# Will this change to a Trainium2 kernel pass its check?

The kernel runs 3 model parts in a row (glmedge, zamba, falcon3) on the 8 cores of one Trainium2 chip. It is written with Tile and Bass and kept as a source tree under src/, which a build step joins into one file. The check builds it, runs it in the instruction-level simulator with the race detector on, and compares the outputs with a reference. The source before the change passes.

## The change

~~~diff
--- a/src/common/arena.py
+++ b/src/common/arena.py
@@ -21,8 +21,11 @@
         return self.tensors[name]
 class Bank:
     def __init__(self, k, name, handle):
-        self.k, self.name = k, name
+        self.k, self.name, self.handle = k, name, handle
         self.f32, self.bf = handle[:], handle[:].bitcast(BF)
+    def resume(self):
+        self.k.now.used.setdefault(self.name, self.handle[:])
+        return self
     def free(self, *marks):
         self.k.last(self.name, *marks)
         self.k.held.discard(self.name)
--- a/src/common/ctx.py
+++ b/src/common/ctx.py
@@ -8,7 +8,7 @@
         engines = (nc.tensor, nc.scalar, nc.vector, nc.gpsimd)
         self.lanes = [Lane(tc, eng, name) for eng, name in zip(engines, ("pe", "act", "dve", "pool"))]
         self.pe, self.act, self.dve, self.pool = self.lanes
-        self.sp, self.now, self.held, self.qkv = nc.sync, None, set(), {}
+        self.sp, self.now, self.held, self.qkv, self.acc = nc.sync, None, set(), {}, None
         self.arena = Arena(nc, stack)
         self.stream = Stream(self)
         self.mm = Ring(self, self.arena.banks[0:4])
--- a/src/common/lanes.py
+++ b/src/common/lanes.py
@@ -31,7 +31,10 @@
             span = self.spans.setdefault(name, {})
             span.update((i, lane.count) for i, lane in enumerate(self.k.lanes) if lane.count > before[i])
     def ends_of(self, name):
-        return self.ends.get(name) or [(self.k.lanes[i], count) for i, count in self.spans[name].items()]
+        if name in self.ends:
+            return self.ends[name]
+        span = self.spans.get(name) or {i: lane.count for i, lane in enumerate(self.k.lanes) if lane.count}
+        return [(self.k.lanes[i], count) for i, count in span.items()]
 @contextmanager
 def section(k, name):
     for lane in k.lanes:
--- /dev/null
+++ b/src/common/warm.py
@@ -0,0 +1,7 @@
+def warm(k, n):
+    bank, taps = k.mm.hold(k.pe), k.t("cbias")
+    wide = taps[:].unsqueeze(1).broadcast_to([128, 4, 128])
+    for _ in range(n):
+        mm = k.pe.matmul(bank.f32.rearrange("p (a b) -> p a b", a=4), lhsT=k.t("ident")[:], rhs=wide, start=True, stop=True)
+    bank.free(k.pe.tick(mm))
+
--- a/src/glmedge/ffn.py
+++ b/src/glmedge/ffn.py
@@ -4,17 +4,18 @@
 def stats(k, b):
     r = k.t(f"r2{b}")[:, 0:1]
     k.now.post(f"r2{b}", norms.gathered(k, r, k.t(f"x1g{b}")[:, :, 256:258], c.D, c.EPS))
-def half(k, b, n):
-    t, now, r = k.t, k.now, k.t(f"r2{b}")[:, 0:1]
-    sil, part = t(f"sil{n}"), t(f"hid{b % 2}")[:, 384 * n : 384 * n + 384]
-    gate, full = product(k, b, f"wg{n}")
+def gate(k, b, n):
+    now, bank, full = k.now, *product(k, b, f"wg{n}")
     k.act.wait(full, *now.get(f"r2{b}"), *now.get(f"sil{n} read"))
-    ready = k.act.tick(k.act.activation(sil[:], gate.f32[:, 0:384], ACTF.Silu, scale=r))
-    gate.free(ready)
-    up, full = product(k, b, f"wu{n}")
-    k.dve.wait(full, ready, *now.get(f"hid{b % 2}{n} read"))
-    ready = k.dve.tick(k.dve.scalar_tensor_tensor(part, up.f32[:, 0:384], r, sil[:], ALU.mult, ALU.mult))
-    up.free(ready)
+    ready = k.act.tick(k.act.activation(k.t(f"sil{n}")[:], bank.f32[:, 0:384], ACTF.Silu, scale=k.t(f"r2{b}")[:, 0:1]))
+    bank.free(ready)
+    now.post(f"sil{n}", ready)
+def up(k, b, n):
+    now, bank, full = k.now, *product(k, b, f"wu{n}")
+    part = k.t(f"hid{b % 2}")[:, 384 * n : 384 * n + 384]
+    k.dve.wait(full, *now.get(f"sil{n}"), *now.get(f"r2{b}"), *now.get(f"hid{b % 2}{n} read"))
+    ready = k.dve.tick(k.dve.scalar_tensor_tensor(part, bank.f32[:, 0:384], k.t(f"r2{b}")[:, 0:1], k.t(f"sil{n}")[:], ALU.mult, ALU.mult))
+    bank.free(ready)
     now.post(f"sil{n} read", ready)
     now.post(f"hid{b % 2}{n}", ready)
     k.last(f"x1g{b}", full, *now.get(f"r2{b}"))
--- a/src/glmedge/qkv.py
+++ b/src/glmedge/qkv.py
@@ -9,10 +9,9 @@
         mm = k.pe.matmul(k.qkv[b].f32, lhsT=hT[:, 8 * h + ch, :], rhs=w[:, ch, :], start=h == ch == 0, stop=h == 1 and ch == 7)
     full = k.pe.tick(mm)
     k.last(f"wqkv{h}", full)
-    if h:
-        split(k, b, k.qkv[b], full)
-def split(k, b, bank, full):
-    t = k.t
+    k.now.post(f"qkv{b}", full)
+def split(k, b):
+    t, bank, full = k.t, k.qkv[b], k.now.get(f"qkv{b}")[0]
     r = t(f"r1{b}")[:, 0:1]
     heads, qkb = bank.f32[:, 0:384].rearrange("p (h e) -> p h e", h=3), t(f"qkb{b % 2}")
     k.act.wait(full, *k.now.get(f"r1{b}"), *k.now.get("rot0 read"))
--- a/src/schedule.py
+++ b/src/schedule.py
@@ -50,69 +50,74 @@
             do(enter.stats, b)
             do(qkv.products, b, 0)
         do(qkv.products, 0, 1)
+        do(qkv.split, 0)
         do(qkv.products, 1, 1)
         do(qkv.columns, 0)
         do(attend.scores, 0)
+        do(qkv.split, 1)
         do(attend.weigh, 0)
         do(qkv.products, 2, 1)
+        do(attend.turn, 0)
         do(qkv.columns, 1)
-        do(attend.turn, 0)
+        do(attend.mix, 0)
         do(attend.scores, 1)
-        do(attend.mix, 0)
+        do(qkv.split, 2)
         do(attend.weigh, 1)
         do(qkv.columns, 2)
+        do(attend.turn, 1)
         do(attend.scores, 2)
-        do(attend.turn, 1)
+        do(attend.mix, 1)
         do(attend.weigh, 2)
-        do(attend.mix, 1)
         do(attend.turn, 2)
         do(attend.mix, 2)
     for b in BLOCKS:
         x.gather(t(f"mixg{b}")[:].rearrange("p r h t -> p r (h t)"), t(f"mixs{b}")[:].rearrange("p h t -> p (h t)"))
     for b in BLOCKS:
         with section(k, f"project{b}") as do:
-            if b == 0:
-                do(project.product, 0)
-            if b < 2:
-                do(project.product, b + 1)
+            do(project.product, b)
             do(project.pack, b)
         x.gather(t(f"x1g{b}")[:], t(f"pay{b}")[:])
     issue("loads3", [k.stream.hold("x1g0"), *load.ffn(k, 1), *load.down(k), *load2.constants(k), *load2.first(k), *load2.gate(k)])
     issue("loads4", [*load3.keys(k, 0), *load3.keys(k, 1)])
     with section(k, "ffn01") as do:
         do(ffn.stats, 0)
-        do(ffn.half, 0, 0)
+        do(ffn.gate, 0, 0)
+        do(ffn.up, 0, 0)
         do(ffn.stats, 1)
-        do(ffn.half, 1, 0)
+        do(ffn.gate, 1, 0)
+        do(ffn.up, 1, 0)
         do(ffn.turn, 0, 0)
-        do(ffn.half, 0, 1)
+        do(ffn.gate, 0, 1)
+        do(ffn.up, 0, 1)
         do(ffn.turn, 1, 0)
-        do(ffn.half, 1, 1)
+        do(ffn.gate, 1, 1)
         do(ffn.turn, 0, 1)
+        do(ffn.up, 1, 1)
         do(down.product, 0)
         do(ffn.turn, 1, 1)
         do(ffn.stats, 2)
-        do(ffn.half, 2, 0)
+        do(ffn.gate, 2, 0)
+        do(ffn.up, 2, 0)
         do(down.product, 1)
         do(ffn.turn, 2, 0)
     for b in (0, 1):
         x.scatter(t(f"recv{b}")[:, :, 0:256], t(f"part{b % 2}")[:, :, 0:256])
     with section(k, "ffn2") as do:
         do(down.leave, 0)
-        do(ffn.half, 2, 1)
+        do(ffn.gate, 2, 1)
         do(down.pack, 0)
+        do(ffn.up, 2, 1)
+    x.gather(t("x1g0")[:], t("pay0")[:])
+    with section(k, "down2") as do:
         do(ffn.turn, 2, 1)
         do(down.product, 2)
         do(down.leave, 1)
         do(down.pack, 1)
-    x.gather(t("x1g0")[:], t("pay0")[:])
     x.scatter(t("recv2")[:, :, 0:256], t("part0")[:, :, 0:256])
     x.gather(t("x1g1")[:], t("pay1")[:])
-    for b in (0, 1):
-        x.rows(0, b, t(f"res2{b}")[:])
     setup.start(k)
     setup3.constants(k)
-    issue("loads5", [*load2.out(k), *load3.constants(k), *load3.products(k), *load3.out(k)])
+    issue("loads5", [k.stream.hold("x1g1"), *load2.out(k), *load3.constants(k), *load3.products(k), *load3.out(k)])
 def layer2(k):
     t, x, issue = k.t, k.exchange, k.stream.issue
     with section(k, "first") as do:
@@ -159,27 +164,29 @@
         do(scan.links, 1, 0)
         do(taps.weigh, 2)
         do(gate.leave, 0)
+        do(inproj.gate, 2)
         do(hand.hand)
     x.gather(t("h3g")[:], t("pay3")[:])
-    x.rows(1, 0, t("res30")[:])
+    for b in (0, 1):
+        x.rows(0, b, t(f"res2{b}")[:])
     with section(k, "products3") as do:
-        do(inproj.gate, 2)
         do(steps.sums, 2)
         do(taps.shift, 2)
-        do(keys.keys, 0)
+        do(scan.mix, 1, 0)
+        do(scan.fades, 1, 1)
+        do(scan.links, 1, 1)
         do(qkv3.products)
     x.gather(t("q3g")[:], t("q3s")[:])
+    x.rows(1, 0, t("res30")[:])
     issue("loads6", [*load3.keys(k, 2), *load3.values(k)])
     setup3.zeros(k)
     with section(k, "ssm1") as do:
-        do(scan.mix, 1, 0)
-        do(scan.fades, 1, 1)
-        do(scan.links, 1, 1)
+        do(scan.mix, 1, 1)
+        do(gate.combine, 1)
         do(taps.columns, 2)
         do(steps.rows, 2)
+        do(keys.keys, 0)
         do(keys.keys, 1)
-        do(scan.mix, 1, 1)
-        do(gate.combine, 1)
         do(scan.fades, 2, 0)
         do(scan.links, 2, 0)
         do(gate.turn, 1)
--- a/src/zamba/gate.py
+++ b/src/zamba/gate.py
@@ -4,8 +4,8 @@
 def combine(k, b):
     t, now, m = k.t, k.now, k.t("m")[:]
     k.dve.wait(*now.get("acc"), *now.get("vskip"), *now.get("m read"))
-    summed = k.dve.tick(k.dve.tensor_tensor(m, now.acc.f32, t("vskip")[:], ALU.add))
-    now.acc.free(summed)
+    summed = k.dve.tick(k.dve.tensor_tensor(m, k.acc.resume().f32, t("vskip")[:], ALU.add))
+    k.acc.free(summed)
     now.post("vskip read", summed)
     k.dve.wait(summed, *now.get(f"sz{b % 2}"))
     gated = k.dve.tick(k.dve.tensor_tensor(m, m, t(f"sz{b % 2}")[:], ALU.mult))
--- a/src/zamba/scan.py
+++ b/src/zamba/scan.py
@@ -36,11 +36,10 @@
 def mix(k, b, r):
     t, now, i = k.t, k.now, ring(b, r)
     mask = t(f"mask{i}")
-    if r == 0:
-        now.acc = k.mm.hold(k.pe)
+    k.acc = k.mm.hold(k.pe) if r == 0 else k.acc.resume()
     k.pe.wait(*now.get(f"mask{i}"), *now.get(f"vdt{r}"))
     for h in range(8):
-        out = now.acc.f32[:, h * 64 : (h + 1) * 64]
+        out = k.acc.f32[:, h * 64 : (h + 1) * 64]
         mm = k.pe.matmul(out, lhsT=mask[:, h, :], rhs=t("vdt")[:, r, h, :], start=r == h == 0, stop=r == b and h == 7)
     full = k.pe.tick(mm)
     now.post(f"mask{i} read", full)
~~~

## Review

The diff moves section boundaries, splits ffn.half into gate and up, makes qkv.split a stage of its own and carries a PSUM bank across sections. The diff changes ends_of and the sections. How do sections, used, ends, spans and the lane counters work in src/common/lanes.py?

~~~text
$ cat -n src/common/lanes.py | sed -n '1,48p'
1	from contextlib import contextmanager
2	class Lane:
3	    def __init__(self, tc, eng, name):
4	        self.eng, self.sem = eng, tc.alloc_semaphore(name)
5	        self.start()
6	    def __getattr__(self, name):
7	        return getattr(self.eng, name)
8	    def start(self):
9	        self.count, self.seen = 0, {}
10	    def tick(self, inst):
11	        inst.then_inc(self.sem, 1)
12	        self.count += 1
13	        return self, self.count
14	    def wait(self, *marks):
15	        for lane, count in filter(None, marks):
16	            if self.seen.get(id(lane), 0) < count:
17	                self.eng.wait_ge(lane.sem, count)
18	                self.seen[id(lane)] = count
19	class Section:
20	    def __init__(self, k):
21	        self.k, self.used, self.ends, self.spans, self.marks = k, {}, {}, {}, {}
22	        self.stage = set()
23	    def post(self, name, *marks):
24	        self.marks[name] = marks
25	    def get(self, name):
26	        return self.marks.get(name, ())
27	    def do(self, stage, *args):
28	        before, self.stage = [lane.count for lane in self.k.lanes], set()
29	        stage(self.k, *args)
30	        for name in self.stage:
31	            span = self.spans.setdefault(name, {})
32	            span.update((i, lane.count) for i, lane in enumerate(self.k.lanes) if lane.count > before[i])
33	    def ends_of(self, name):
34	        return self.ends.get(name) or [(self.k.lanes[i], count) for i, count in self.spans[name].items()]
35	@contextmanager
36	def section(k, name):
37	    for lane in k.lanes:
38	        lane.start()
39	    done, k.now = {}, Section(k)
40	    with k.tc.tile_critical(name=name, done=done):
41	        yield k.now.do
42	        for lane in k.lanes:
43	            if lane.count:
44	                done[lane.sem, lane.count] = []
45	        for tensor, whole in k.now.used.items():
46	            for lane, count in k.now.ends_of(tensor):
47	                done.setdefault((lane.sem, count), []).append(whole)
48	    k.now = None
~~~

Section lines 36 to 48 show lane counters restarted per section and one tile_critical whose done map frees each used tensor at the marks of ends_of. How do t, last, held, Arena and banks fill used, stage and ends in src/common/ctx.py?

~~~text
$ cat -n src/common/ctx.py | sed -n '1,23p'
1	from src.common.arena import Arena, Ring
2	from src.common.lanes import Lane
3	from src.common.stream import Stream
4	class Ctx:
5	    def __init__(self, tc, ins, outs, stack):
6	        nc = tc.nc
7	        self.tc, self.nc, self.ins, self.outs, self.stack = tc, nc, ins, outs, stack
8	        engines = (nc.tensor, nc.scalar, nc.vector, nc.gpsimd)
9	        self.lanes = [Lane(tc, eng, name) for eng, name in zip(engines, ("pe", "act", "dve", "pool"))]
10	        self.pe, self.act, self.dve, self.pool = self.lanes
11	        self.sp, self.now, self.held, self.qkv = nc.sync, None, set(), {}
12	        self.arena = Arena(nc, stack)
13	        self.stream = Stream(self)
14	        self.mm = Ring(self, self.arena.banks[0:4])
15	        self.tr = Ring(self, self.arena.banks[4:6])
16	        self.sm = Ring(self, self.arena.banks[6:8])
17	    def t(self, name):
18	        if self.now:
19	            self.now.used[name] = self.arena[name][:]
20	            self.now.stage.add(name)
21	        return self.arena[name]
22	    def last(self, name, *marks):
23	        self.now.ends[name] = marks
~~~

The section code frees tensors by name at recorded marks. Where does src/common/arena.py place tensors and banks, and what do Bank, Ring and hold record?

~~~text
$ cat -n src/common/arena.py | sed -n '1,40p'
1	from concourse import mybir
2	from src.common.types import BF, F32, P
3	KB = 1024
4	BASE, SIZE = 16512, 212_800
5	class Arena:
6	    def __init__(self, nc, stack):
7	        self.nc, self.tensors, self.spans = nc, {}, {}
8	        left = nc._sbuf_addr_for_side("left")
9	        stack.enter_context(nc.sbuf_tensor("arena", [P, BASE - left + SIZE], mybir.dt.uint8))
10	        self.banks = [nc.alloc_psum_tensor(f"bank{i}", [P, 512], F32) for i in range(8)]
11	    def place(self, name, offset, shape, dtype=BF):
12	        size = 4 if dtype == F32 else 2
13	        for n in shape[1:]:
14	            size *= n
15	        assert offset % 32 == 0 and offset + size <= SIZE, (name, offset, size)
16	        assert name not in self.tensors, name
17	        self.spans[name] = (offset, offset + size)
18	        self.tensors[name] = self.nc.alloc_sbuf_tensor_at(name, list(shape), dtype, offset=BASE + offset)
19	        return self.tensors[name]
20	    def __getitem__(self, name):
21	        return self.tensors[name]
22	class Bank:
23	    def __init__(self, k, name, handle):
24	        self.k, self.name = k, name
25	        self.f32, self.bf = handle[:], handle[:].bitcast(BF)
26	    def free(self, *marks):
27	        self.k.last(self.name, *marks)
28	        self.k.held.discard(self.name)
29	class Ring:
30	    def __init__(self, k, banks):
31	        self.k, self.banks, self.turn = k, banks, 0
32	    def hold(self, lane):
33	        handle = self.banks[self.turn % len(self.banks)]
34	        self.turn += 1
35	        name = handle.name
36	        assert name not in self.k.held, f"{name} is still in use"
37	        self.k.held.add(name)
38	        self.k.now.used[name] = handle[:]
39	        lane.wait(*self.k.now.ends.get(name, ()))
40	        return Bank(self.k, name, handle)
~~~

Context and arena lines show ends overwritten by last, used and stage filled by t (do in src/common/lanes.py makes the spans from stage), and held kept across sections. The schedule decides the order. Which first loads and first sections do lines 1 to 75 of src/schedule.py fix?

~~~text
$ cat -n src/schedule.py | sed -n '1,78p'
1	from src.common import consts
2	from src.common import plan as m
3	from src.common.exchange import Exchange
4	from src.common.lanes import section
5	from src.common.types import BF
6	from src.falcon3 import attend as attend3
7	from src.falcon3 import hand, keys
8	from src.falcon3 import load as load3
9	from src.falcon3 import out as out3
10	from src.falcon3 import plan as plan3
11	from src.falcon3 import qkv as qkv3
12	from src.falcon3 import setup as setup3
13	from src.glmedge import attend, down, enter, ffn, load, project, qkv
14	from src.glmedge import plan as plan1
15	from src.zamba import gate, inproj, scan, setup, steps, taps
16	from src.zamba import load as load2
17	from src.zamba import plan as plan2
18	BLOCKS = range(3)
19	def run(k):
20	    place(k)
21	    with k.tc.manual_schedule():
22	        start(k)
23	        layer1(k)
24	        layer2(k)
25	def place(k):
26	    consts.place(k, m.CONST)
27	    plan1.place(k.arena)
28	    plan2.place(k.arena)
29	    plan3.place(k.arena)
30	    k.y = [[k.nc.dram_tensor(f"y{layer}_{b}", [128, 8, 256], BF)[:] for b in BLOCKS] for layer in range(2)]
31	def start(k):
32	    t = k.t
33	    k.sp_id, k.pool_id, k.dve_id = k.sp.partition_id(), k.pool.partition_id(), k.dve.partition_id()
34	    issue = k.stream.issue
35	    issue("constants", load.constants(k), k.act)
36	    issue("loads1", [*load.block(k, 0), *load.attention(k, 0), *load.block(k, 1), *load.block(k, 2), *load.attention(k, 1)])
37	    issue("loads2", [*load.out(k), *load.residual(k), *load.ffn(k, 0)])
38	    consts.build(k)
39	    qkv.double(k)
40	    for b in BLOCKS:
41	        k.pool.memset(t(f"pay{b}")[:], 0.0)
42	    buffers = [t(f"{name}{b}")[:] for name in ("mixg", "x1g", "recv") for b in BLOCKS] + [t(n)[:] for n in ("h3g", "q3g", "m3g", "y3g")]
43	    k.exchange = Exchange(k, buffers + k.y[0] + k.y[1], 25)
44	def layer1(k):
45	    t, x, issue = k.t, k.exchange, k.stream.issue
46	    with section(k, "attention") as do:
47	        do(consts.columns, 26)
48	        for b in BLOCKS:
49	            do(enter.columns, b)
50	            do(enter.stats, b)
51	            do(qkv.products, b, 0)
52	        do(qkv.products, 0, 1)
53	        do(qkv.products, 1, 1)
54	        do(qkv.columns, 0)
55	        do(attend.scores, 0)
56	        do(attend.weigh, 0)
57	        do(qkv.products, 2, 1)
58	        do(qkv.columns, 1)
59	        do(attend.turn, 0)
60	        do(attend.scores, 1)
61	        do(attend.mix, 0)
62	        do(attend.weigh, 1)
63	        do(qkv.columns, 2)
64	        do(attend.scores, 2)
65	        do(attend.turn, 1)
66	        do(attend.weigh, 2)
67	        do(attend.mix, 1)
68	        do(attend.turn, 2)
69	        do(attend.mix, 2)
70	    for b in BLOCKS:
71	        x.gather(t(f"mixg{b}")[:].rearrange("p r h t -> p r (h t)"), t(f"mixs{b}")[:].rearrange("p h t -> p (h t)"))
72	    for b in BLOCKS:
73	        with section(k, f"project{b}") as do:
74	            if b == 0:
75	                do(project.product, 0)
76	            if b < 2:
77	                do(project.product, b + 1)
78	            do(project.pack, b)
~~~

The first part of src/schedule.py fixes the first loads and the first sections. How do the hand, products3 and ssm1 sections and what follows them stand in lines 159 to 224?

~~~text
$ cat -n src/schedule.py | sed -n '159,224p'
159	        do(scan.links, 1, 0)
160	        do(taps.weigh, 2)
161	        do(gate.leave, 0)
162	        do(hand.hand)
163	    x.gather(t("h3g")[:], t("pay3")[:])
164	    x.rows(1, 0, t("res30")[:])
165	    with section(k, "products3") as do:
166	        do(inproj.gate, 2)
167	        do(steps.sums, 2)
168	        do(taps.shift, 2)
169	        do(keys.keys, 0)
170	        do(qkv3.products)
171	    x.gather(t("q3g")[:], t("q3s")[:])
172	    issue("loads6", [*load3.keys(k, 2), *load3.values(k)])
173	    setup3.zeros(k)
174	    with section(k, "ssm1") as do:
175	        do(scan.mix, 1, 0)
176	        do(scan.fades, 1, 1)
177	        do(scan.links, 1, 1)
178	        do(taps.columns, 2)
179	        do(steps.rows, 2)
180	        do(keys.keys, 1)
181	        do(scan.mix, 1, 1)
182	        do(gate.combine, 1)
183	        do(scan.fades, 2, 0)
184	        do(scan.links, 2, 0)
185	        do(gate.turn, 1)
186	        do(steps.values, 2)
187	        do(gate.out, 1)
188	    x.scatter(t("recv1")[:], t("part1")[:])
189	    issue("loads7", load3.keys(k, 3))
190	    for b in BLOCKS:
191	        x.store(0, b)
192	    with section(k, "scan2") as do:
193	        do(scan.mix, 2, 0)
194	        do(scan.fades, 2, 1)
195	        do(scan.links, 2, 1)
196	        do(qkv3.turned)
197	        do(keys.keys, 2)
198	        do(scan.mix, 2, 1)
199	        do(scan.fades, 2, 2)
200	        do(scan.links, 2, 2)
201	        do(qkv3.columns)
202	        do(keys.keys, 3)
203	        do(scan.mix, 2, 2)
204	        do(gate.combine, 2)
205	        do(attend3.scores)
206	        do(gate.turn, 2)
207	        do(attend3.turn)
208	        do(attend3.mix)
209	    x.gather(t("m3g")[:], t("m3s")[:])
210	    with section(k, "out2") as do:
211	        do(gate.out, 2)
212	        do(gate.leave, 1)
213	    x.scatter(t("recv2")[:], t("part0")[:])
214	    x.rows(1, 1, t("res31")[:])
215	    with section(k, "out3") as do:
216	        do(out3.out)
217	    x.gather(t("y3g")[:], t("y3s")[:])
218	    for b in (0, 1):
219	        x.store(1, b)
220	    k.sp.dma_start(out=k.outs[2].rearrange("i (r f) -> i r f", r=8), in_=t("y3g")[:])
221	    with section(k, "end") as do:
222	        do(gate.leave, 2)
223	    x.rows(1, 2, t("res32")[:])
224	    x.store(1, 2)
~~~

How does src/common/stream.py work in lines 1 to 27?

~~~text
$ cat -n src/common/stream.py | sed -n '1,27p'
1	class Stream:
2	    DEPTH = 16
3	    def __init__(self, k):
4	        self.k, self.turn = k, 0
5	        self.sems = [k.tc.alloc_semaphore(f"load{i}") for i in range(self.DEPTH)]
6	    def issue(self, name, loads, lane=None):
7	        k, done, landed, held = self.k, {}, {}, []
8	        queue = lane.eng if lane else k.sp
9	        with k.nc.allow_non_contiguous_dma(reason="columns of weights and small constants"):
10	            with k.tc.tile_critical(name=name, done=done):
11	                for tensor, place, source in loads:
12	                    if source is None:
13	                        queue.keepalive_nop([queue.lower_ap(place)])
14	                        held.append(k.arena[tensor][:])
15	                        continue
16	                    sem = self.sems[self.turn % self.DEPTH]
17	                    self.turn += 1
18	                    before = landed.get(id(sem), 0)
19	                    if before:
20	                        queue.wait_ge(sem, before)
21	                    queue.dma_start(out=place, in_=source).then_inc(sem, 16)
22	                    landed[id(sem)] = before + 16
23	                    done.setdefault((sem, before + 16), []).extend([k.arena[tensor][:], *held])
24	                    held = []
25	    def hold(self, tensor):
26	        place = self.k.arena[tensor][:]
27	        return tensor, place, None
~~~

Open hazards: accumulator bank carried over, mask, vdt, sil and hid waits, PSUM rings. How does src/zamba/scan.py order bank, masks and vdt?

~~~text
$ cat -n src/zamba/scan.py | sed -n '1,47p'
1	from src.common.types import ACTF, ALU, P
2	def ring(b, r):
3	    return (b * (b + 1) // 2 + r) % 2
4	def fades(k, b, r):
5	    t, now, runT, i = k.t, k.now, k.t("runT"), ring(b, r)
6	    fade = t(f"fade{i}")
7	    k.pe.wait(*now.get(f"runT{b}"))
8	    for q in range(2):
9	        bank = k.sm.hold(k.pe)
10	        heads = bank.f32.rearrange("p (h t) -> p h t", h=4)
11	        for h in range(4):
12	            pick = lambda name: t(name)[:, 4 * q + h : 4 * q + h + 1].broadcast_to([72, P])
13	            k.pe.matmul(heads[:, h, :], lhsT=pick("sel"), rhs=runT[:, b, :], start=h == 0, stop=False)
14	            mm = k.pe.matmul(heads[:, h, :], lhsT=runT[:, r, :], rhs=pick("nsel"), start=False, stop=r < b and h == 3)
15	        if r == b:
16	            later = t("fbias")[:].unsqueeze(1).broadcast_to([P, 4, P])
17	            mm = k.pe.matmul(heads, lhsT=t("ident")[:], rhs=later, start=False, stop=True)
18	        full = k.pe.tick(mm)
19	        k.act.wait(full, *now.get(f"fade{i} read"))
20	        ready = k.act.tick(k.act.activation(fade[:, 4 * q : 4 * q + 4, :], heads, ACTF.Exp))
21	        bank.free(ready)
22	    now.post(f"fade{i}", ready)
23	def links(k, b, r):
24	    t, now, i, bank = k.t, k.now, ring(b, r), k.tr.hold(k.pe)
25	    k.pe.wait(*now.get(f"pgT{b}"))
26	    full = k.pe.tick(k.pe.matmul(bank.f32[:, 0:P], lhsT=t("pgT")[:, 0, r, :], rhs=t("pgT")[:, 1, b, :], start=True, stop=True))
27	    k.act.wait(full, *now.get("link read"))
28	    ready = k.act.tick(k.act.copy(t("link")[:], bank.f32[:, 0:P]))
29	    bank.free(ready)
30	    k.dve.wait(ready, *now.get(f"fade{i}"), *now.get(f"mask{i} read"))
31	    both = t("link")[:].unsqueeze(1).broadcast_to([P, 8, P])
32	    ready = k.dve.tick(k.dve.tensor_tensor(t(f"mask{i}")[:], t(f"fade{i}")[:], both, ALU.mult))
33	    now.post("link read", ready)
34	    now.post(f"fade{i} read", ready)
35	    now.post(f"mask{i}", ready)
36	def mix(k, b, r):
37	    t, now, i = k.t, k.now, ring(b, r)
38	    mask = t(f"mask{i}")
39	    if r == 0:
40	        now.acc = k.mm.hold(k.pe)
41	    k.pe.wait(*now.get(f"mask{i}"), *now.get(f"vdt{r}"))
42	    for h in range(8):
43	        out = now.acc.f32[:, h * 64 : (h + 1) * 64]
44	        mm = k.pe.matmul(out, lhsT=mask[:, h, :], rhs=t("vdt")[:, r, h, :], start=r == h == 0, stop=r == b and h == 7)
45	    full = k.pe.tick(mm)
46	    now.post(f"mask{i} read", full)
47	    now.post("acc", full)
~~~

Lines 36 to 47 show mix(1,0) taking an mm bank and, in its own code, waiting on marks of its section; by lines 2 and 3, ring(1,0)=1 and ring(1,1)=0. How does src/zamba/gate.py read and free that bank?

~~~text
$ cat -n src/zamba/gate.py | sed -n '1,41p'
1	from src.common import norms, partial, payload
2	from src.common.types import ALU, F32, P
3	from src.zamba import config as c
4	def combine(k, b):
5	    t, now, m = k.t, k.now, k.t("m")[:]
6	    k.dve.wait(*now.get("acc"), *now.get("vskip"), *now.get("m read"))
7	    summed = k.dve.tick(k.dve.tensor_tensor(m, now.acc.f32, t("vskip")[:], ALU.add))
8	    now.acc.free(summed)
9	    now.post("vskip read", summed)
10	    k.dve.wait(summed, *now.get(f"sz{b % 2}"))
11	    gated = k.dve.tick(k.dve.tensor_tensor(m, m, t(f"sz{b % 2}")[:], ALU.mult))
12	    now.post(f"sz{b % 2} read", gated)
13	    k.pool.wait(gated, *now.get("mb read"))
14	    half = k.pool.tick(k.pool.tensor_copy(t("mb")[:], m))
15	    square = norms.squares(k, t("ss4")[:, 0:1], m, gated, *now.get("ss read"))
16	    now.post("m read", half, square)
17	    now.post("ss", square)
18	    now.post("mb", half)
19	def turn(k, b):
20	    t, now = k.t, k.now
21	    read, ready = payload.flip(k, t("mT")[:], t("mb")[:], t("gains")[:, 22:26], *now.get("mb"), *now.get("mT read"))
22	    now.post("mb read", read)
23	    now.post("mT", ready)
24	def out(k, b):
25	    t, now, name = k.t, k.now, f"part{b % 2}"
26	    full, ends = partial.product(k, name, t("mT"), "wo2", c.OCH, *now.get("mT"))
27	    now.post("mT read", full)
28	    k.dve.wait(*now.get("ss"))
29	    stat = k.dve.tick(k.dve.tensor_copy(t(name)[:, :, 256:258].bitcast(F32), t("ss4")[:, 0:1].unsqueeze(1).broadcast_to([P, 8, 1])))
30	    now.post("ss read", stat)
31	    k.last(name, *ends, stat)
32	def leave(k, b):
33	    t, recv = k.t, k.t(f"recv{b}")
34	    r = t(f"r4{b}")[:, 0:1]
35	    factor = norms.gathered(k, r, recv[:, :, 256:258], c.INNER, c.EPS)
36	    bank, full = partial.total_pe(k, recv)
37	    k.last(f"recv{b}", full, factor)
38	    k.dve.wait(full, factor)
39	    ready = k.dve.tick(k.dve.scalar_tensor_tensor(t(f"res3{b}")[:], bank.f32[:, 0:256], r, t(f"res2{b}")[:], ALU.mult, ALU.add))
40	    bank.free(ready)
41	    k.now.post(f"res3{b}", ready)
~~~

Lines 4 to 9 show combine waiting for acc, reading the bank on DVE and freeing it; line 39 shows leave reading res2b. Whether the mm ring meets the held bank depends on holds in between. How do half and turn in src/glmedge/ffn.py guard sil and hid?

~~~text
$ cat -n src/glmedge/ffn.py | sed -n '1,40p'
1	from src.common import norms
2	from src.common.types import ACTF, ALU, P
3	from src.glmedge import config as c
4	def stats(k, b):
5	    r = k.t(f"r2{b}")[:, 0:1]
6	    k.now.post(f"r2{b}", norms.gathered(k, r, k.t(f"x1g{b}")[:, :, 256:258], c.D, c.EPS))
7	def half(k, b, n):
8	    t, now, r = k.t, k.now, k.t(f"r2{b}")[:, 0:1]
9	    sil, part = t(f"sil{n}"), t(f"hid{b % 2}")[:, 384 * n : 384 * n + 384]
10	    gate, full = product(k, b, f"wg{n}")
11	    k.act.wait(full, *now.get(f"r2{b}"), *now.get(f"sil{n} read"))
12	    ready = k.act.tick(k.act.activation(sil[:], gate.f32[:, 0:384], ACTF.Silu, scale=r))
13	    gate.free(ready)
14	    up, full = product(k, b, f"wu{n}")
15	    k.dve.wait(full, ready, *now.get(f"hid{b % 2}{n} read"))
16	    ready = k.dve.tick(k.dve.scalar_tensor_tensor(part, up.f32[:, 0:384], r, sil[:], ALU.mult, ALU.mult))
17	    up.free(ready)
18	    now.post(f"sil{n} read", ready)
19	    now.post(f"hid{b % 2}{n}", ready)
20	    k.last(f"x1g{b}", full, *now.get(f"r2{b}"))
21	def product(k, b, name):
22	    x, w, bank = k.t(f"x1g{b}"), k.t(name), k.mm.hold(k.pe)
23	    for ch in range(c.CHUNKS):
24	        j = ch % 2 * P
25	        mm = k.pe.matmul(bank.f32[:, 0:384], lhsT=x[:, ch // 2, j : j + P], rhs=w[:, ch, :], start=ch == 0, stop=ch == c.CHUNKS - 1)
26	    full = k.pe.tick(mm)
27	    k.last(name, full)
28	    return bank, full
29	def turn(k, b, n):
30	    now, bank, hid = k.now, k.tr.hold(k.pe), k.t(f"hid{b % 2}")
31	    k.pe.wait(*now.get(f"hid{b % 2}{n}"))
32	    for i in range(3):
33	        first = 384 * n + i * P
34	        flip = k.pe.transpose(bank.bf[:, i * P : (i + 1) * P], hid[:, first : first + P], k.t("ident")[:])
35	    full = k.pe.tick(flip)
36	    now.post(f"hid{b % 2}{n} read", full)
37	    k.act.wait(full, *now.get(f"hidT{b % 2} read"))
38	    ready = k.act.tick(k.act.copy(k.t(f"hidT{b % 2}")[:, 3 * n : 3 * n + 3, :], bank.bf[:, 0:384].rearrange("p (i t) -> p i t", t=P)))
39	    bank.free(ready)
40	    now.post(f"hidT{b % 2}{n}", ready)
~~~

In lines 7 to 40, up waits for sil and the hid read. A sharper hazard appeared: keys.keys(0) moves from products3 behind loads6, which loads keys 2. Which buffer does src/falcon3/load.py fill for keys 0 and 2?

~~~text
$ cat -n src/falcon3/load.py | sed -n '1,15p'
1	from src.common.loads import rows
2	from src.falcon3 import config as c
3	def constants(k):
4	    for name in ("cos", "sin"):
5	        yield f"{name}3", k.t(f"{name}3")[:], k.ins[f"falcon3_{name}"][0, :].partition_broadcast(c.SEQ)
6	def keys(k, piece):
7	    past = k.ins["falcon3_k_past"][4 * piece : 4 * piece + 4, 0]
8	    yield f"kc{piece % 2}", k.t(f"kc{piece % 2}")[:], past.rearrange("b (p j) e -> p b j e", j=2)
9	def products(k):
10	    for first, wide, name in ((0, 256, "q"), (256, 128, "k"), (384, 128, "v")):
11	        yield "w3", k.t("w3")[:, :, first : first + wide], rows(k.ins[f"falcon3_w_{name}"])
12	def out(k):
13	    yield "wo3", k.t("wo3")[:], rows(k.ins["falcon3_w_o"])
14	def values(k):
15	    yield "vc", k.t("vc")[:], k.ins["falcon3_v_past"][:, 0].rearrange("b (p j) e -> p b j e", j=2)
~~~

Lines 6 to 8 send pieces 0 and 2 both to kc0, so loads6 with keys 2, which the change leaves ahead of ssm1, would reload kc0 before keys.keys(0). Which kc buffer does src/falcon3/keys.py read for piece 0, and what does it write?

~~~text
$ cat -n src/falcon3/keys.py | sed -n '1,18p'
1	from src.common.types import P
2	def keys(k, piece):
3	    kc, kT, marks = k.t(f"kc{piece % 2}"), k.t(f"kT{piece // 2}"), []
4	    for pair in range(2):
5	        bank = k.tr.hold(k.pe)
6	        for b in range(2):
7	            for e in range(2):
8	                for j in range(2):
9	                    at = ((b * 2 + e) * 2 + j) * P
10	                    flip = k.pe.transpose(bank.bf[:, at : at + P], kc[:, 2 * pair + b, j, e * P : (e + 1) * P], k.t("ident")[:])
11	        full = k.pe.tick(flip)
12	        lane, copy = ((k.dve, k.dve.tensor_copy), (k.act, k.act.copy))[pair]
13	        at = piece % 2 * 4 + 2 * pair
14	        lane.wait(full)
15	        marks.append(lane.tick(copy(kT[:, at : at + 2, :, :], bank.bf.rearrange("p (b e s) -> p b e s", b=2, e=2))))
16	        bank.free(marks[-1])
17	    k.now.post(f"kT{piece}", *marks)
18	    k.last(f"kc{piece % 2}", full)
~~~

Line 3 reads kc0 for pieces 0 and 2, so piece 0 would be transposed from piece 2's bytes. A build stop could come first: acc stays held from products3 into ssm1. How many mm banks does src/falcon3/qkv.py take in products?

~~~text
$ cat -n src/falcon3/qkv.py | sed -n '1,56p'
1	from concourse import bass
2	from src.common import norms
3	from src.common.types import ACTF, ALU, P
4	from src.falcon3 import config as c
5	def products(k):
6	    t, x, bank = k.t, k.t("h3g"), k.mm.hold(k.pe)
7	    r = t("r5")[0 : c.SEQ, 0:1]
8	    factor = norms.gathered(k, r, x[0 : c.SEQ, :, 64:66], c.D, c.EPS)
9	    for ch in range(c.CHUNKS):
10	        j = ch % 2 * c.SEQ
11	        mm = k.pe.matmul(bank.f32[0 : c.SEQ, :], lhsT=x[:, ch // 2, j : j + c.SEQ], rhs=t("w3")[:, ch, :], start=ch == 0, stop=ch == c.CHUNKS - 1)
12	    full = k.pe.tick(mm)
13	    k.act.wait(full, factor)
14	    ready = k.act.tick(k.act.activation(t("q3s")[:], bank.f32[0 : c.SEQ, :], ACTF.Copy, scale=r))
15	    bank.free(ready)
16	    k.last("q3s", ready)
17	def turned(k):
18	    t, pair = k.t, lambda lane_id: bass.ds(lane_id // 2 * 2, 2)
19	    v = k.pool.tick(k.pool.tensor_copy(t("own3")[:], t("q3g")[:, pair(k.pool_id), 384:512]))
20	    src = t("q3g")[:, pair(k.dve_id), 0:384].rearrange("p g (h e) -> p g h e", h=3)
21	    parts = []
22	    for i, name in enumerate(("cos3", "sin3")):
23	        parts.append(t(f"turn{i}")[:].rearrange("p (g h) e -> p g h e", h=3))
24	        for g in range(2):
25	            wide = t(name)[:].unsqueeze(1).broadcast_to([c.SEQ, 3, P])
26	            ready = k.dve.tick(k.dve.tensor_tensor(parts[i][:, g], src[:, g], wide, ALU.mult))
27	    (cos, sin), qr, kr = parts, t("qr"), t("kr")
28	    k.dve.wait(ready)
29	    k.dve.tensor_tensor(qr[:, :, 0, :], cos[:, :, 0, :], sin[:, :, 1, :], ALU.subtract)
30	    k.dve.tensor_tensor(qr[:, :, 1, :], cos[:, :, 1, :], sin[:, :, 0, :], ALU.add)
31	    k.dve.tensor_tensor(kr[:, 0, :], cos[:, 0, 2, :], sin[:, 1, 2, :], ALU.subtract)
32	    ready = k.dve.tick(k.dve.tensor_tensor(kr[:, 1, :], cos[:, 1, 2, :], sin[:, 0, 2, :], ALU.add))
33	    k.now.post("turned", ready, v)
34	def columns(k):
35	    t, half, bank = k.t, k.t("half")[:], k.tr.hold(k.pe)
36	    q = bank.f32[:, 0:64].rearrange("p (e g b) -> p e g b", e=2, g=2)
37	    kn = bank.f32[:, 64:96].rearrange("p (e b) -> p e b", e=2)
38	    v = bank.f32[0 : c.MINE, 96:352]
39	    k.pe.wait(*k.now.get("turned"))
40	    for e in range(2):
41	        for g in range(2):
42	            k.pe.matmul(q[:, e, g, :], lhsT=t("qr")[:, g, e, :], rhs=half, start=True, stop=True)
43	        k.pe.matmul(kn[:, e, :], lhsT=t("kr")[:, e, :], rhs=half, start=True, stop=True)
44	    full = k.pe.tick(k.pe.matmul(v, lhsT=half, rhs=t("own3")[:], start=True, stop=True))
45	    k.dve.wait(full)
46	    k.dve.tensor_copy(t("kTn")[:], kn)
47	    diag = t("qbd")[:].rearrange("p e j (i s) -> p e j i s", s=c.STEP)
48	    for e in range(2):
49	        src = q[:, e].rearrange("p g (j i) -> p j i g", i=c.EACH)
50	        k.dve.tensor_copy(diag[:, e, :, :, 0:2], src)
51	        ready = k.dve.tick(k.dve.tensor_copy(t("qall")[:, e, :, 0:8].rearrange("p j (i g) -> p j i g", g=2), src))
52	    k.act.wait(ready)
53	    vn = k.act.tick(k.act.copy(t("vn")[:], v))
54	    bank.free(vn)
55	    k.now.post("columns", ready)
56	    k.now.post("vn", vn)
~~~

Lines 6 and 15 show one mm bank, taken and freed, so the held accumulator bank is not met before combine(1). The kc0 reload is decided by printed lines; does the check on the changed kernel show wrong values in the third layer?

## Verdict

1. The change splits ffn.half into gate and up, makes qkv.split a stage of its own, carries the accumulator bank from products3 into ssm1, moves exchanges, and moves keys.keys(0) from products3 to ssm1.
2. Accumulator bank: between mix(1,0) and combine(1), qkv3.products takes one mm bank (falcon3/qkv.py 6, 15), fades take sm and links tr, so the ring does not reach the held bank. An early end mark would be covered by PE order. taps.shift was not read; open, low weight.
3. ffn: up waits for sil, r2 and the hid read; gate waits for the sil read.
4. rows of res2 move later; leave (gate.py 39) only reads res2.
5. Weightiest: load.py 6 to 8 put pieces 0 and 2 into kc0. Before, keys.keys(0) read kc0 in products3, ahead of loads6 with piece 2. Now loads6 still precedes ssm1, where keys.keys(0) runs. Tile orders the DMA before that read, so nothing races, but keys.py 3 to 15 transpose piece 2 into kT0 in place of piece 0. The scores of the first four batch rows use wrong keys, so the third output likely differs.

Forecast: wrong values.

## The check

~~~text
tile_stack_glmedge_zamba_falcon3.py: 41 modules, 1472 lines
Relative error of output 0 in the simulator: 4.263e-03
Relative error of output 1 in the simulator: 6.463e-03
Relative error of output 2 in the simulator: 1.604e-01
E   AssertionError: relative error 1.603983e-01 > 2e-2 in output 2
E   assert 0.1603983139694267 < 0.02
1 failed
~~~

## Finding the cause

The check fails with a relative error of 0.16 in output 2 alone, which matches piece 2 in place of piece 0. A return of keys.keys(0) to products3 puts kT0 beside the scan stages. Where does src/common/plan.py put KT and A5?

~~~text
$ grep -rnE . src/common/plan.py
1:W_QKV, W_O1, W_G, W_U, W_D, W_U1, W_U2 = 0, 16384, 24576, 49152, 73728, 98304, 114688
2:W_Z2, W_O2, W_3, KT = W_QKV, W_G, W_G + 16384, W_G + 32768
3:CACHE_V, CACHE_K, W_O3 = W_U1, W_O1, W_D + 16384
4:G_3 = W_D
5:CONST = 119296
6:A1 = CONST + 12288
7:A2 = A1 + 13056
8:A3 = A2 + 8704
9:A4 = A3 + 13056
10:A5 = A4 + 13056
11:A6 = A5 + 11520
12:A7 = A6 + 7680
13:A8 = A7 + 6144
14:A9 = A8 + 6528
15:END = 212_800
~~~

How do lines 155 to 205 of the changed src/schedule.py read, around products3, loads6 and ssm1?

~~~text
$ cat -n src/schedule.py | sed -n '155,215p'
155	        do(steps.rows, 1)
156	        do(steps.values, 1)
157	        do(gate.out, 0)
158	    x.scatter(t("recv0")[:], t("part0")[:])
159	    x.rows(0, 2, t("res22")[:])
160	    with section(k, "hand") as do:
161	        do(inproj.values, 2)
162	        do(steps.widths, 2)
163	        do(scan.fades, 1, 0)
164	        do(scan.links, 1, 0)
165	        do(taps.weigh, 2)
166	        do(gate.leave, 0)
167	        do(inproj.gate, 2)
168	        do(hand.hand)
169	    x.gather(t("h3g")[:], t("pay3")[:])
170	    for b in (0, 1):
171	        x.rows(0, b, t(f"res2{b}")[:])
172	    with section(k, "products3") as do:
173	        do(steps.sums, 2)
174	        do(taps.shift, 2)
175	        do(scan.mix, 1, 0)
176	        do(scan.fades, 1, 1)
177	        do(scan.links, 1, 1)
178	        do(qkv3.products)
179	    x.gather(t("q3g")[:], t("q3s")[:])
180	    x.rows(1, 0, t("res30")[:])
181	    issue("loads6", [*load3.keys(k, 2), *load3.values(k)])
182	    setup3.zeros(k)
183	    with section(k, "ssm1") as do:
184	        do(scan.mix, 1, 1)
185	        do(gate.combine, 1)
186	        do(taps.columns, 2)
187	        do(steps.rows, 2)
188	        do(keys.keys, 0)
189	        do(keys.keys, 1)
190	        do(scan.fades, 2, 0)
191	        do(scan.links, 2, 0)
192	        do(gate.turn, 1)
193	        do(steps.values, 2)
194	        do(gate.out, 1)
195	    x.scatter(t("recv1")[:], t("part1")[:])
196	    issue("loads7", load3.keys(k, 3))
197	    for b in BLOCKS:
198	        x.store(0, b)
199	    with section(k, "scan2") as do:
200	        do(scan.mix, 2, 0)
201	        do(scan.fades, 2, 1)
202	        do(scan.links, 2, 1)
203	        do(qkv3.turned)
204	        do(keys.keys, 2)
205	        do(scan.mix, 2, 1)
206	        do(scan.fades, 2, 2)
207	        do(scan.links, 2, 2)
208	        do(qkv3.columns)
209	        do(keys.keys, 3)
210	        do(scan.mix, 2, 2)
211	        do(gate.combine, 2)
212	        do(attend3.scores)
213	        do(gate.turn, 2)
214	        do(attend3.turn)
215	        do(attend3.mix)
~~~

src/common/plan.py puts KT at 57344, W_G 24576 plus 32768, and CONST at 119296 below A5, so kT0 and the scan tensors in A5 lie apart; lines 172 to 189 confirm the order. Does a return of keys.keys(0) to the end of products3, ahead of loads6, bring output 2 back under the limit?

The check names output 2, the third layer, with relative error 1.604e-01 against 2e-2; outputs 0 and 1 are within it. src/falcon3/load.py lines 6 to 8 load piece 0 and piece 2 into the one tensor kc0. Line 181 of src/schedule.py issues loads6 with piece 2, and the change moved do(keys.keys, 0) behind it, to line 188 in ssm1. With piece 2 loaded ahead of that read, src/falcon3/keys.py transposes piece 2 into the first half of kT0. Piece 0 is lost unread, and its four batch rows are scored against the keys of piece 2. No order is missing; the program order itself is wrong.

~~~diff
--- a/src/schedule.py
+++ b/src/schedule.py
@@ -176,6 +176,7 @@
         do(scan.fades, 1, 1)
         do(scan.links, 1, 1)
         do(qkv3.products)
+        do(keys.keys, 0)
     x.gather(t("q3g")[:], t("q3s")[:])
     x.rows(1, 0, t("res30")[:])
     issue("loads6", [*load3.keys(k, 2), *load3.values(k)])
@@ -185,7 +186,6 @@
         do(gate.combine, 1)
         do(taps.columns, 2)
         do(steps.rows, 2)
-        do(keys.keys, 0)
         do(keys.keys, 1)
         do(scan.fades, 2, 0)
         do(scan.links, 2, 0)
~~~

The check likely passes: kc0 is read before loads6 reloads it, so output 2 likely returns below 2e-2 and outputs 0 and 1 likely keep their errors. The q3s end mark precedes the keys stage, so the q3g gather likely still starts early.

~~~text
tile_stack_glmedge_zamba_falcon3.py: 41 modules, 1472 lines
Relative error of output 0 in the simulator: 4.263e-03
Relative error of output 1 in the simulator: 6.463e-03
Relative error of output 2 in the simulator: 7.217e-03
1 passed
~~~

The fix was run again with one part left out at a time (lines of the changed kernel):
- src/schedule.py:179: needed; without it: E   concourse.bass_interp.WorkerFailure: Worker process crashed during simulation: 1 (exit code 1), 2 (exit code 1), 3 (exit code 1), 5 (exit code 1), 6 (exit code 1), 7 (exit code 1)
- src/schedule.py:188: needed; without it: E   AssertionError: relative error 1.603983e-01 > 2e-2 in output 2

## Why

In src/falcon3/load.py, pieces 0 and 2 of the past keys share the tensor kc0. The change moved keys.keys(0) from products3 into ssm1, while loads6, which loads piece 2, stayed ahead of ssm1 in src/schedule.py. The transposes for piece 0 then took piece 2 from kc0 and filled their part of kT0 with it. The check reported a relative error of 1.604e-01 in output 2; outputs 0 and 1 stayed below the limit. With keys.keys(0) at the end of products3 and removed from ssm1, it passed at 7.217e-03. With both calls kept, the error was again 1.603983e-01, which bears out the late read.

In the source before the change and in the version that passed, keys.keys(0) stood ahead of loads6; in the two versions with wrong values, a call of it stood behind loads6.

Read before the verdict: src/common/lanes.py:1-48, src/common/ctx.py:1-23, src/common/arena.py:1-40, src/schedule.py:1-78, src/schedule.py:159-224, src/common/stream.py:1-27, src/zamba/scan.py:1-47, src/zamba/gate.py:1-41, src/glmedge/ffn.py:1-40, src/falcon3/load.py:1-15, src/falcon3/keys.py:1-18, src/falcon3/qkv.py:1-56.
